# Will this change to a Trainium2 kernel pass its check?

The kernel runs 3 model parts in a row (dinov, qwen, clip) on the 8 cores of one Trainium2 chip. It is written with Tile and Bass and kept as a source tree under src/, which a build step joins into one file. The check builds it, runs it in the instruction-level simulator with the race detector on, and compares the outputs with a reference. The source before the change passes.

## The change

~~~diff
--- a/src/clip/plan.py
+++ b/src/clip/plan.py
@@ -32,6 +32,6 @@
     landing = streams(2560, 1920, "a") | streams(2560, 1920, "b") | streams(1280, 960, "c")
     p.row("qwen.wgate2", "start:rest", **landing, hid_b=2560, x_out=(640, 3), rowmax=(32, 8))
     p.row("qwen.orecv", "last:rest", w_q=7680)
-    p.banks(0, "start:rest", warm=1, t=(1, 2), mm=(1, 3), s=(1, 2))
+    p.banks(0, "start:rest", t=(1, 2), mm=(1, 3), s=(1, 2))
     return p
 
--- a/src/common/arena.py
+++ b/src/common/arena.py
@@ -1,6 +1,6 @@
 import math
 from concourse import mybir
-from src.common.names import P
+from src.common.names import F32, P
 STAGES = (
     "ln1", "attend", "oproj", "gates", "gates2", "down",
     "chains", "passes", "last",
@@ -68,6 +68,8 @@
         return self._tile(self.arena.sbuf, self.plan.sbuf, 1, slot, shape, dtype, name)
     def bank(self, slot, shape, dtype, name=None):
         return self._tile(self.arena.psum, self.plan.psum, BANK_BYTES, slot, shape, dtype, name)
+    def whole(self, slot, dtype=F32, name=None):
+        return self.bank(slot, [P, BANK_BYTES // mybir.dt.size(dtype)], dtype, name)
 class Arena:
     def __init__(self, tc, stack, plans):
         check(plans, "sbuf", END)
--- a/src/common/layer.py
+++ b/src/common/layer.py
@@ -31,7 +31,7 @@
 class Layer:
     def __init__(self, tc, tiles, exchange, stream, consts, ins, out):
         self.tc, self.nc, self.ins, self.out = tc, tc.nc, ins, out
-        self.tile, self.bank = tiles.tile, tiles.bank
+        self.tile, self.bank, self.whole = tiles.tile, tiles.bank, tiles.whole
         self.exchange, self.stream, self.counters = exchange, stream, stream.counters
         self.consts = consts
         self.ident, self.ident_f, self.ones, self.ones_f = consts.ident, consts.ident_f, consts.ones, consts.ones_f
--- a/src/dinov/down.py
+++ b/src/dinov/down.py
@@ -1,5 +1,5 @@
 from src.common.matmul import copy_out, sums, turns
-from src.common.names import ALU, BF16, F32, P
+from src.common.names import ALU, BF16, P
 from src.dinov.config import DH, FT, G, TG, TH, TL
 from src.dinov.loads import DR
 NDR = 2 * FT // DR
@@ -44,7 +44,7 @@
     for i, half in halves:
         item = todo[i][1]
         if half == 0:
-            accs[i] = k.bank("down", [P, 512], F32)[:, 0 : item[2].stop - item[2].start]
+            accs[i] = k.whole("down")[:, 0 : item[2].stop - item[2].start]
         first = down(k, item, accs[i], half)
         if half == 0:
             k.stream.passed(("down", i), first)
--- a/src/dinov/gate_up.py
+++ b/src/dinov/gate_up.py
@@ -64,7 +64,7 @@
     nc.vector.tensor_tensor(out=k.x2h[:, 1], in0=k.x2h[:, 1], in1=bias, op=ALU.add)
 def by_groups(k):
     A, B = range(CORES), range(CORES, CORES + CORES // 2)
-    bank = lambda i: k.bank(f"b{i}", [P, 512], F32)
+    bank = lambda i: k.whole(f"b{i}")
     y = [[(bank(0), 0), (bank(1), 7)], [(bank(2), 0), (bank(3), 7)]]
     st = [bank(4), bank(5)]
     oproj(k, y[0], 0, A)
@@ -102,7 +102,7 @@
 def all_at_once(k):
     for f in range(SPLIT, FT):
         i = 2 * (f % 4)
-        gate_up_tile(k, f, [0, 1, 2, 3], [k.bank(f"b{b}", [P, 512], F32) for b in (i, i + 1)])
+        gate_up_tile(k, f, [0, 1, 2, 3], [k.whole(f"b{b}") for b in (i, i + 1)])
         if f % FPC == FPC - 1:
             send_hidden(k, f + 1 - FPC, f + 1)
         if f == FT - 2:
--- a/src/dinov/project.py
+++ b/src/dinov/project.py
@@ -1,5 +1,5 @@
 from src.common.matmul import copy_out, sums
-from src.common.names import F32, P
+from src.common.names import P
 from src.dinov.config import (
     BIAS_K01, BIAS_Q01, BIAS_QK2, COL_K01, COL_Q01, COL_QK2, COL_V, E, HD, KT, NC, chunk_at,
 )
@@ -8,7 +8,7 @@
     BIAS = {"q01": BIAS_Q01, "k01": BIAS_K01, "qk2": BIAS_QK2}
     def __init__(self, k, what, c, peer):
         self.k, self.what, self.tok = k, what, chunk_at(c, peer)
-        self.acc = k.bank(f"p{what}", [P, 512], F32)[:, 0 : self.tok.stop - self.tok.start]
+        self.acc = k.whole(f"p{what}")[:, 0 : self.tok.stop - self.tok.start]
         at, h = self.COLS[what], (k.h_peer if peer else k.h_own)[c]
         sums(k.nc, self.acc, [(k.w_qkv[:, j, at : at + P], h[:, j, :]) for j in range(KT)])
     def store(self):
@@ -27,7 +27,7 @@
 class EarlyV:
     def __init__(self, k, t):
         self.k, self.t = k, t
-        self.acc = k.bank("pq01" if t % 2 else "pk01", [P, 512], F32)[:, 0:HD]
+        self.acc = k.whole("pq01" if t % 2 else "pk01")[:, 0:HD]
     def run(self, js):
         pairs = [(self.k.h_own[self.t][:, j, :], self.k.w_qkv[:, j, COL_V:]) for j in js]
         sums(self.k.nc, self.acc, pairs, first=js[0] == 0, last=js[-1] == KT - 1)
--- a/src/dinov/stages.py
+++ b/src/dinov/stages.py
@@ -14,7 +14,7 @@
     k.exp_ring = [k.tile(f"exp{i}", [P, 2, UB * P], BF16) for i in range(RING)]
     k.score_ps = [k.bank(f"score{i}", [P, 2, 512], F32) for i in range(2)]
     k.acc_ps = k.bank("acc", [P, 3, 512], F32)
-    k.side_ps = k.bank("side", [P, 512], F32)
+    k.side_ps = k.whole("side")
     exact_attention(k)
     attention_section(k)
     k.exchange.broadcast(k.gotA[:], k.mixA[:], rearrange=ALL_TO_ALL)
--- a/src/dinov/start.py
+++ b/src/dinov/start.py
@@ -52,7 +52,7 @@
         self.raw_q, self.raw_k, self.raw_v = k.raw_q[:], k.raw_k[:], k.raw_v[:]
         self.sq = {n: k.tile(f"sq_{n}", [P, T], BF16) for n in ("q01", "k01", "qk2")}
         self.own_bias = lambda i, a, b: k.bias_row[:, i, a:b]
-        self.bank = lambda slot: k.bank(slot, [P, 512], F32)
+        self.bank = lambda slot: k.whole(slot)
         self.chunks = []
     def warm(self, n):
         warm(self.k.nc, self.bank("pq01")[:], self.k.zeros[:, 0:P], self.k.zeros[:], n)
--- a/src/qwen/attention.py
+++ b/src/qwen/attention.py
@@ -39,7 +39,7 @@
         nc.vector.tensor_scalar_mul(p[:, :self.keys], p[:, :self.keys], top[:, 2:3])
     def turn(self, r):
         cx, nc, full = self.cx, self.cx.nc, self.full
-        view = cx.room(f"ps_p{self.l}_{self.ch}_{r}", BF16, 2, self.l, self.ch)[:].rearrange("p (b r) -> p b r", r=P)
+        view = cx.room(f"ps_p{self.l}_{self.ch}_{r}", BF16, self.l, self.ch)[:].rearrange("p (b r) -> p b r", r=P)
         turned(nc, cx.ident, view, self.p[r][:], self.blocks)
         rows = slice(r * RP, (r + 1) * RP)
         copy_out(nc.scalar, self.pT[:, :full, rows], view[:, :full, :RP])
@@ -57,7 +57,7 @@
     sx.score(1)
     yield 164 * n, 0
     first = ch * (CT // P)
-    ps = cx.room(f"ps_vT{l}_{ch}", BF16, 2, l, ch)
+    ps = cx.room(f"ps_vT{l}_{ch}", BF16, l, ch)
     for b, (at, size) in enumerate(blocks[first:]):
         turns(nc, cx.ident, [(ps[:size, b * E:(b + 1) * E], cx.vT[:, at:at + size])])
     sx.normalize(0)
@@ -76,7 +76,7 @@
             sx.normalize(r + 1)
         heat(cx, HEAT_TURN)
         yield 164 * n + 61 * len(blocks), 250 + 250 * n if r + 1 < RT else 600
-    ps = cx.room(f"ps_mix{l}_{ch}", F32, 4, l, ch)
+    ps = cx.room(f"ps_mix{l}_{ch}", F32, l, ch)
     sums(nc, ps[:, :ROWS], [(cx.v[:size, b, :], sx.pT[:size, b, :]) for b, (at, size) in enumerate(blocks)])
     mix = cx.tile("mix", [P, HQ, PT], BF16, f"mix{l}_{ch}")
     copy_out(nc.scalar, mix[:].rearrange("p h t -> p (h t)"), ps[:, :ROWS])
@@ -90,7 +90,7 @@
     x = cx.x[ch]
     for i in range(2):
         ks = slice(i * 6, (i + 1) * 6)
-        ps = cx.room(f"ps_o{l}_{ch}_{i}", F32, 4, l, ch)
+        ps = cx.room(f"ps_o{l}_{ch}_{i}", F32, l, ch)
         for m in range(6):
             sums(nc, ps[:, m * PT:(m + 1) * PT], [(w[i][:, h, m * P:(m + 1) * P], mix[:, h, :]) for h in range(HQ)])
         view = ps[:, :6 * PT].rearrange("p (m t) -> p m t", t=PT)
--- a/src/qwen/config.py
+++ b/src/qwen/config.py
@@ -23,8 +23,8 @@
         self.turn = 0
         for name in ("h1", "qT", "mix", "h2", "hid", "h1in", "h2in", "orecv", "yin", "split"):
             setattr(self, name, {})
-    def room(self, name, dt, size, l, ch):
-        return self.bank("f" if self.early and l == ch == 0 else "m", [P, 2048 // size], dt, name)
+    def room(self, name, dtype, l, ch):
+        return self.whole("f" if self.early and l == ch == 0 else "m", dtype, name)
 def input_shard_spec():
     return {
         "w_q": (None, None, "hbm"),
--- a/src/qwen/ffn.py
+++ b/src/qwen/ffn.py
@@ -29,7 +29,7 @@
     for m, which, part in order:
         n, cols = fw(m), tile_cols(cx, l, which, m)
         if part == 0:
-            banks[m, which] = cx.bank("f", [P, 512], F32, f"ps_{which}{l}_{ch}_{m}")
+            banks[m, which] = cx.whole("f", name=f"ps_{which}{l}_{ch}_{m}")
         ps = banks[m, which][:n, :CT]
         ks = range(part * QUANTUM, (part + 1) * QUANTUM)
         mms = sums(nc, ps, [(cols(k), h2(k)) for k in ks], first=part == 0, last=part == parts[-1])
@@ -54,7 +54,7 @@
                 solo_down_tile(cx, l, ch, m, send[:, :, m - lo, :], send)
                 yield FT * 164, 0
                 continue
-            ps = cx.bank("f", [P, 512], F32, f"ps_y{l}_{ch}_{m}")
+            ps = cx.whole("f", name=f"ps_y{l}_{ch}_{m}")
             mms = sums(nc, ps[:, :CT], down_pairs(w, hid, m, range(0, 4)), last=False)
             passed(cx, ("d", l, ch, m), mms[0])
             yield 4 * 164, 0
@@ -90,7 +90,7 @@
     sum_piece(cx, ch, i, recv, out=xb[:].rearrange("p m t -> p (m t)"))
     yield 0, 0 if ch and hi == KT else 2000
     yield Need("out link")
-    ps = cx.room(f"ps_out{ch}_{i}", BF16, 2, 1, ch)
+    ps = cx.room(f"ps_out{ch}_{i}", BF16, 1, ch)
     turns(nc, cx.ident, [(ps[:OT, m * P:(m + 1) * P], xb[:, m, :]) for m in range(hi - lo)])
     rows = cx.tile("rows", [OT, (hi - lo) * P], BF16, f"rows{ch}_{i}")
     copy_out(nc.scalar, rows[:], ps[:OT, :(hi - lo) * P])
@@ -106,7 +106,7 @@
     for m in range(FT):
         n = fw(m)
         th = cx.tile("th", [P, CT], F32)
-        banks = [cx.bank("f", [P, 512], F32, f"ps_{which}{l}_{ch}_{m}") for which in ("gate", "up")]
+        banks = [cx.whole("f", name=f"ps_{which}{l}_{ch}_{m}") for which in ("gate", "up")]
         gate, up = (bank[:n, :CT] for bank in banks)
         summed, bent, out = counts(cx)
         act, dve = Waits(nc.scalar), Waits(nc.vector)
@@ -129,7 +129,7 @@
 def solo_down_tile(cx, l, ch, m, dst, send):
     nc, w, hid = cx.nc, cx.weights["down", l], cx.hid[ch]
     summed, _, out = counts(cx)
-    ps = cx.bank("f", [P, 512], F32, f"ps_y{l}_{ch}_{m}")
+    ps = cx.whole("f", name=f"ps_y{l}_{ch}_{m}")
     add_up = lambda: sums(nc, ps[:, :CT], down_pairs(w, hid, m, range(FT)))[-1]
     step = (add_up, nc.scalar, lambda: copy_out(nc.scalar, dst, to_owners(ps), scale=0.5))
     relay(cx.tc, f"down{l}_{ch}_{m}", summed, out, [step], reads=[hid, w[m // 3]], writes=[ps, send])
--- a/src/qwen/norm.py
+++ b/src/qwen/norm.py
@@ -17,7 +17,7 @@
     dg = cx.tile("rdiag", [OT, OT], F32, name + "_d")
     nc.vector.tensor_scalar_mul(dg[:], cx.ident_f[:OT, :OT], r[:, 1:2])
     yield 0, 1500
-    ps = cx.room(name + "_b", F32, 4, 1, 0)
+    ps = cx.room(name + "_b", F32, 1, 0)
     sums(nc, ps[:, :OT], [(cx.ones_f[:OT], dg[:])])
     yield 100, 300
     return ps[:, :OT]
@@ -28,7 +28,7 @@
     r = cx.tile("r0", [PT, 4], F32, f"r0_{ch}")
     nc.scalar.activation(out=sq[:], in_=xin[:], func=ACTF.Square, accum_out=r[:, 0:1])
     powers(nc, [(r[:, 2:3], -0.5), (r[:, 3:4], 0.5)], r[:, 0:1], r[:, 1:2], cx.eps[:PT], scale=1.0 / D)
-    xps = cx.room(f"ps_x{ch}", BF16, 2, 0, 0)
+    xps = cx.room(f"ps_x{ch}", BF16, 0, 0)
     turns(nc, cx.ident, [(xps[:, k * PT:(k + 1) * PT], xin[:, k:D:KT]) for k in range(KT)])
     view = xps[:, :KT * PT].rearrange("p (k t) -> p k t", t=PT)
     h1 = cx.tile("h1", [P, KT, PT], BF16, f"h1_0_{ch}")
@@ -38,7 +38,7 @@
     tables = cx.tile("tab", [P, 3, PT], F32, f"tab{ch}")
     inv = cx.tile("inv", [P, PT], BF16, f"inv{ch}")
     def finish():
-        ps = cx.room(f"ps_r{ch}", F32, 4, 0, 0)
+        ps = cx.room(f"ps_r{ch}", F32, 0, 0)
         for i in (1, 0):
             column = r[:, 2 + i:3 + i].to_broadcast([PT, P])
             sums(nc, ps[:, i * PT:(i + 1) * PT], [(column, cx.ident_f[0:PT, 0:PT])])
@@ -49,7 +49,7 @@
     bias = {name: (cx.brow[:, i * E:(i + 1) * E], inv[:]) for i, name in enumerate(order)}
     cx.h1[ch] = SimpleNamespace(at=lambda k: h1[:, k, :], rstd=tables[:, 2], tables=tables, bias=bias, finish=finish)
 def residual(cx, ch):
-    ps = cx.room(f"ps_res{ch}", BF16, 2, 0, 0)
+    ps = cx.room(f"ps_res{ch}", BF16, 0, 0)
     turns(cx.nc, cx.ident, [(ps[:, k * OT:(k + 1) * OT], cx.xin[ch][:OT, k * P:(k + 1) * P]) for k in range(KT)])
     copy_out(cx.nc.scalar, cx.x[ch][:].rearrange("p k t -> p (k t)"), ps[:, :KT * OT])
     yield 400, 0
@@ -58,7 +58,7 @@
     sq = cx.tile("osend", [P, KT, OT], BF16, name + "_sq")
     nc.scalar.activation(out=sq[:], in_=x[:], func=ACTF.Square)
     yield 0, 800
-    ps = cx.room(name + "_ps", F32, 4, 0 if by_table else 1, 0)
+    ps = cx.room(name + "_ps", F32, 0 if by_table else 1, 0)
     if by_table:
         column_sums(nc, ps[:, :OT], cx.ones, sq[:])
         r = rstd_by_table(cx, name, ps[:, :OT], OT)
--- a/src/qwen/qkv.py
+++ b/src/qwen/qkv.py
@@ -21,7 +21,7 @@
     nc.vector.tensor_tensor(out=out, in0=a[:], in1=b[:], op=ALU.add)
 def keys_values(cx, l, ch):
     nc, h1 = cx.nc, cx.h1[ch]
-    ps = [cx.room(f"ps_{what}{l}_{ch}", F32, 4, l, ch)[:, :PT] for what in "kv"]
+    ps = [cx.room(f"ps_{what}{l}_{ch}", F32, l, ch)[:, :PT] for what in "kv"]
     own = slice(ch * CT, ch * CT + PT)
     for i, what in enumerate("kv"):
         w, = cx.weights[what, l]
@@ -44,7 +44,7 @@
     qT = cx.tile("qT", [P, HQ, PT], BF16, f"qT{l}_{ch}")
     cx.qT[ch] = qT[:].rearrange("p h t -> p (h t)")
     for part in range(2):
-        ps = cx.room(f"ps_q{l}_{ch}_{part}", F32, 4, l, ch)
+        ps = cx.room(f"ps_q{l}_{ch}_{part}", F32, l, ch)
         acc = lambda i: ps[:, i * PT:(i + 1) * PT]
         for half in range(2):
             for k in range(half * 6, half * 6 + 6):
--- a/src/qwen/stages.py
+++ b/src/qwen/stages.py
@@ -1,7 +1,7 @@
 from src.common.driver import Need, PeDriver
 from src.common.exchange import Block
 from src.common.matmul import warm
-from src.common.names import BF16, CORES, ENG, F32, P
+from src.common.names import BF16, CORES, ENG, P
 from src.common.rows import Handover
 from src.qwen import loads, start
 from src.qwen.attention import attention, project
@@ -56,14 +56,14 @@
         elif ch == 0:
             yield Need("h2", *steps[i + 1])
             cx.outbound.open(y_landing(cx, *steps[i + 1]))
-            cx.at_last()
+            cx.stream.passed("last pass", None)
             drv.post("out link")
 def after(event, gen):
     yield Need(*event)
     yield from gen
 def heat(cx, n, cols=512):
     if cx.early and n:
-        junk = cx.bank("f", [P, 512], F32, f"junk{cx.nc.next_id()}")
+        junk = cx.whole("f", name=f"junk{cx.nc.next_id()}")
         warm(cx.nc, junk[:, :cols], cx.ones[:], cx.ones[:, 0:1].to_broadcast([P, cols]), n)
 def ahead(*parts):
     cx = Qwen(*parts)
@@ -71,8 +71,8 @@
     cx.stream.plan(loads.plan(cx))
     start.ahead(cx)
     return cx, Handover(cx.exchange, [t[:] for t in cx.xin], start.token_rows(cx))
-def run(cx, outbound, at_last):
-    cx.outbound, cx.at_last = outbound, at_last
+def run(cx, outbound):
+    cx.outbound = outbound
     with cx.tc.manual_schedule(engines={ENG.PE, ENG.Activation, ENG.DVE, ENG.Pool}):
         first, second = (chain_landing(cx, 0, ch, pair=False) for ch in range(CHUNKS))
         cx.exchange.open(first + second)
--- a/src/qwen/start.py
+++ b/src/qwen/start.py
@@ -61,14 +61,14 @@
     load_vectors(cx)
 def gain_columns(cx):
     gains = 2 * LAYERS * KT
-    ps = cx.room("ps_prm", BF16, 2, 0, 1)
+    ps = cx.room("ps_prm", BF16, 0, 1)
     cx.vec.turn(cx.nc, ps, cx.ident, gains)
     copy_out(cx.nc.vector, cx.vec.cols[:], ps[:, :gains])
 def rope_tables(cx):
     nc, half = cx.nc, E // 2
     both = cx.cs[:].rearrange("p c (i j) e -> p c i j e", i=2)
     copy_out(nc.vector, both[:, :, :, 1], both[:, :, :, 0])
-    ps = cx.room("ps_rope", BF16, 2, 0, 1)
+    ps = cx.room("ps_rope", BF16, 0, 1)
     view = ps[:, :2 * CHUNKS * PT].rearrange("p (c i t) -> p c i t", c=CHUNKS, i=2)
     src = lambda ch, i: cx.cs[:, ch, 2 * i:2 * i + 2, :].rearrange("p a e -> p (a e)")
     turns(nc, cx.ident, [(view[:, ch, i], src(ch, i)) for ch in range(CHUNKS) for i in range(2)])
--- a/src/schedule.py
+++ b/src/schedule.py
@@ -28,8 +28,9 @@
         first = dinov.start(*of("dinov"))
         second, to_second = qwen.ahead(*of("qwen"))
         dinov.finish(first, Outbound(to_second, images[0]))
+        third, to_third = clip.ahead(*of("clip"))
         stream.plan({("g", 0, 1, 1 + i): [store] for i, store in enumerate(images[0].stores(8))})
-        third, to_third = clip.ahead(*of("clip"))
-        qwen.run(second, Outbound(to_third, images[1]), lambda: clip.beside(third))
+        stream.plan({"last pass": [lambda _: clip.beside(third)]})
+        qwen.run(second, Outbound(to_third, images[1]))
         clip.run(third, images[1].stores(4))
 
~~~

## Review

The diff drops the warm bank from clip's PSUM row, routes bank tiles through a new whole helper, and moves clip.ahead before stream.plan with clip.beside planned under a "last pass" key. Where are these keys and the beside function defined?

~~~text
$ grep -rnE 'last pass|beside|at_last|\.passed\(|def passed|stream\.plan|def plan|"warm"|\bwarm\b' src
src/qwen/stages.py:3:from src.common.matmul import warm
src/qwen/stages.py:59:            cx.at_last()
src/qwen/stages.py:67:        warm(cx.nc, junk[:, :cols], cx.ones[:], cx.ones[:, 0:1].to_broadcast([P, cols]), n)
src/qwen/stages.py:71:    cx.stream.plan(loads.plan(cx))
src/qwen/stages.py:74:def run(cx, outbound, at_last):
src/qwen/stages.py:75:    cx.outbound, cx.at_last = outbound, at_last
src/qwen/plan.py:2:def plan(before):
src/qwen/loads.py:31:def plan(cx):
src/qwen/loads.py:44:def passed(cx, anchor, inst):
src/qwen/loads.py:45:    cx.stream.passed(anchor, inst)
src/schedule.py:31:        stream.plan({("g", 0, 1, 1 + i): [store] for i, store in enumerate(images[0].stores(8))})
src/schedule.py:33:        qwen.run(second, Outbound(to_third, images[1]), lambda: clip.beside(third))
src/common/layer.py:4:def plan():
src/common/stream.py:26:    def plan(self, jobs):
src/common/stream.py:29:    def passed(self, anchor, inst):
src/common/matmul.py:18:def warm(nc, out, weights, moving, count):
src/common/planner.py:20:        self.busy, self.end, self.warm = 0.0, 0.0, False
src/common/planner.py:23:        self.warm = self.warm and self.busy >= self.LOW
src/common/planner.py:24:        took = cost if self.warm else cost * self.SLOW
src/common/planner.py:27:        self.warm = self.warm or self.busy > self.HIGH
src/clip/stages.py:9:from src.clip.start import beside_last, first_norm, first_residual, spread_first_gains, spread_vectors, token_rows
src/clip/stages.py:60:def beside(k):
src/clip/stages.py:61:    beside_last(k)
src/clip/stages.py:62:    k.stream.plan(first_loads(k))
src/clip/start.py:42:def beside_last(k):
src/clip/plan.py:2:def plan(before):
src/clip/plan.py:35:    p.banks(0, "start:rest", warm=1, t=(1, 2), mm=(1, 3), s=(1, 2))
src/clip/attention.py:2:from src.clip.qkv import beside
src/clip/attention.py:119:            beside(k, copy_out(nc.vector, dst, src, bias=bias[half]), k.planner.mark)
src/clip/qkv.py:27:def beside(k, later, earlier):
src/clip/qkv.py:54:        beside(k, upper, lower)
src/dinov/stages.py:25:    k.stream.plan(loads.plan(k))
src/dinov/stages.py:29:    k.stream.passed("exchanged", attention(k))
src/dinov/down.py:50:            k.stream.passed(("down", i), first)
src/dinov/start.py:2:from src.common.matmul import spread, warm
src/dinov/start.py:57:    def warm(self, n):
src/dinov/start.py:58:        warm(self.k.nc, self.bank("pq01")[:], self.k.zeros[:, 0:P], self.k.zeros[:], n)
src/dinov/start.py:61:        self.warm(WARM)
src/dinov/start.py:64:        self.warm(2)
src/dinov/plan.py:2:def plan(before):
(46 lines in all)
~~~

The grep placed stream.plan and stream.passed at lines 26 and 29 of src/common/stream.py, and clip.beside, which itself plans jobs, at line 60 of src/clip/stages.py; at most 40 of 46 lines were printed. What do plan and passed do when a job plans further jobs or receives None?

~~~text
$ cat -n src/common/stream.py | sed -n '1,70p'
1	from src.common.names import BF16, ENG, P
2	from src.common.sync import Section, follow
3	LANES = 12
4	def by_tile(w):
5	    return w.rearrange("(k p) n -> p k n", p=P)
6	def by_partition(w):
7	    return w.rearrange("(p k) n -> p k n", p=P)
8	def in_parts(tile, src, count):
9	    return [(tile[:, k : k + count], src[:, k : k + count]) for k in range(0, src.shape[1], count)]
10	class Load:
11	    def __init__(self, make, window):
12	        self.make, self.window = make, window
13	def onto(tile, parts, window=None):
14	    return Load(lambda: (tile, parts), window)
15	def weight(layer, key, slot, shape, parts, window=4):
16	    def make():
17	        tiles = layer.weights.setdefault(key, [])
18	        tiles.append(layer.tile(slot, shape, BF16, "_".join(map(str, ("w", *key, len(tiles))))))
19	        return tiles[-1], parts(tiles[-1])
20	    return Load(make, window)
21	class Stream:
22	    def __init__(self, tc, counters):
23	        self.tc, self.counters = tc, counters
24	        self.sections = []
25	        self.waiting = {}
26	    def plan(self, jobs):
27	        for anchor, some in jobs.items():
28	            self.waiting.setdefault(anchor, []).extend(some)
29	    def passed(self, anchor, inst):
30	        for job in self.waiting.pop(anchor, ()):
31	            self.issue(job, inst) if isinstance(job, Load) else job(inst)
32	    def small(self, out, in_, queue=ENG.SP):
33	        nc = self.tc.nc
34	        engine = {ENG.SP: nc.sync, ENG.Activation: nc.scalar, ENG.Pool: nc.gpsimd}[queue]
35	        return engine.dma_start(out=out, in_=in_)
36	    def issue(self, load, after=None):
37	        tile, parts = load.make()
38	        lane = self.counters.count(f"weights{len(self.sections) % LANES}")
39	        with Section(self.tc, f"load{len(self.sections)}") as section:
40	            for out, in_ in parts:
41	                lane.mark(self.tc.nc.sync.dma_start(out=out, in_=in_), by=16)
42	            section.finished(lane, lane.n, tile)
43	        behind = [] if after is None else [after]
44	        if load.window:
45	            behind += self.sections[-load.window :][:1] if len(self.sections) >= load.window else []
46	        for earlier in behind:
47	            follow(self.tc, section.body, earlier, "pace the weight stream")
48	        self.sections.append(section.body)
49	        return section.body
~~~

Stream jobs wait in a dict keyed by anchor, and passed pops the key and calls plain jobs with the instruction. The diff shows bank placement through _tile in src/common/arena.py, which the change extends with whole. How are bank slots placed, checked for overlap and released, and how does a missing slot name behave?

~~~text
$ cat -n src/common/arena.py | sed -n '1,80p'
1	import math
2	from concourse import mybir
3	from src.common.names import P
4	STAGES = (
5	    "ln1", "attend", "oproj", "gates", "gates2", "down",
6	    "chains", "passes", "last",
7	    "start", "rest",
8	)
9	BANK_BYTES = 2048
10	SIZES = {
11	    "shared": 1600,
12	    "kept": 12544,
13	    "small": 1376,
14	    "early": 12288,
15	    "queue": 36864,
16	    "late": 38656,
17	    "wide": 72640,
18	    "right": 36864,
19	}
20	AREAS, END = {}, 0
21	for _name, _size in SIZES.items():
22	    AREAS[_name] = END
23	    END += _size
24	class Slot:
25	    def __init__(self, start, size, bufs, life):
26	        first, _, last = life.partition(":")
27	        self.start, self.size, self.bufs, self.end = start, size, bufs, start + size * bufs
28	        self.first, self.last = STAGES.index(first), STAGES.index(last or first)
29	    def meets(self, other):
30	        bytes_meet = self.start < other.end and other.start < self.end
31	        return bytes_meet and self.first <= other.last and other.first <= self.last
32	class Plan:
33	    def __init__(self, layer, before=()):
34	        self.layer, self.sbuf, self.psum = layer, {}, {}
35	        self.places = dict(AREAS)
36	        for plan in before:
37	            self.places |= {f"{plan.layer}.{name}": slot.start for name, slot in plan.sbuf.items()}
38	    def row(self, at, life, **slots):
39	        return self._row(self.sbuf, self.places.get(at, at), life, slots)
40	    def banks(self, at, life, **slots):
41	        return self._row(self.psum, at, life, slots)
42	    def _row(self, space, at, life, slots):
43	        for name, size in slots.items():
44	            assert name not in space, f"{self.layer}: slot {name} is planned twice"
45	            size, bufs = size if isinstance(size, tuple) else (size, 1)
46	            slot = Slot(at, size, bufs, life)
47	            if name != "_":
48	                space[name] = slot
49	                self.places[name] = slot.start
50	            at = slot.end
51	        return at
52	def check(plans, space, end):
53	    slots = [(f"{p.layer}.{name}", s) for p in plans for name, s in getattr(p, space).items()]
54	    for i, (name, s) in enumerate(slots):
55	        assert s.end <= end, f"{space}: {name} ends at {s.end}, behind {end}"
56	        for other, o in slots[:i]:
57	            assert not s.meets(o), f"{space}: {name} ({s.start}-{s.end}) and {other} ({o.start}-{o.end}) meet"
58	class Tiles:
59	    def __init__(self, arena, plan):
60	        self.arena, self.plan = arena, plan
61	    def _tile(self, pool, space, unit, slot, shape, dtype, name):
62	        s = space[slot]
63	        size = math.prod(shape[1:]) * mybir.dt.size(dtype)
64	        assert shape[0] <= P and size <= s.size * unit, f"{self.plan.layer}.{slot}: {shape} needs {size} bytes"
65	        tag = f"{self.plan.layer}_{slot}"
66	        return pool.tile(shape, dtype, name=name or tag, tag=tag, bufs=s.bufs, offset=s.start * unit)
67	    def tile(self, slot, shape, dtype, name=None):
68	        return self._tile(self.arena.sbuf, self.plan.sbuf, 1, slot, shape, dtype, name)
69	    def bank(self, slot, shape, dtype, name=None):
70	        return self._tile(self.arena.psum, self.plan.psum, BANK_BYTES, slot, shape, dtype, name)
71	class Arena:
72	    def __init__(self, tc, stack, plans):
73	        check(plans, "sbuf", END)
74	        check(plans, "psum", 8)
75	        self.sbuf = stack.enter_context(tc.sbuf_pool(name="sbuf", bufs=1, reuse_waits="tile"))
76	        self.psum = stack.enter_context(tc.psum_pool(name="psum", bufs=1, reuse_waits="tile"))
77	        self.layers = {p.layer: Tiles(self, p) for p in plans}
~~~

Clip banks shift from t 1-2, mm 3-5, s 6-7 to t 0-1, mm 2-4, s 5-6. The bank slots of the qwen layer decide which qwen tiles lie under the shifted clip banks. Which banks do f and m of src/qwen/plan.py occupy, and for which stages are they live?

~~~text
$ cat -n src/qwen/plan.py | sed -n '1,70p'
1	from src.common.arena import Plan
2	def plan(before):
3	    p = Plan("qwen", before)
4	    at = p.row(
5	        "kept", "down:passes", mask=3200, kT=1280, vT=1280, v=1280, prm=192, gpk=32, rope=640, pos=64, prows=256
6	    )
7	    at = p.row(at, "down:last", x0=1920, x1=1920)
8	    p.row(
9	        at, "chains:passes", rstd=(160, 2), r0=(32, 2), inv=(160, 2), top=(32, 4), rcol=(32, 2), rdiag=(160, 2),
10	        ropea1=320, ropeb1=320,
11	    )
12	    at = p.row("early", "chains:last", xb=(320, 4))
13	    p.row(at, "chains:passes", sm=(2560, 2), pT=4800, ropea3=960)
14	    at = p.row("queue", "down:passes", wk=3072, wv=3072, wq10=4608, wq11=4608, wq00=4608, wq01=4608)
15	    p.row(at, "down:last", wgate0=6144, wup0=6144)
16	    p.row("wq00", "last", rows=(1024, 8))
17	    at = p.row("late", "chains:last", hid=5760, h2all=(7680, 2), yrecv=7680, ysend=(2560, 2), ysum=2560)
18	    p.row(at, "chains:passes", h2=(960, 2))
19	    at = p.row("wide", "chains:passes", h1=(1920, 2), tab=(960, 2), qT=(960, 2), nrm=1920)
20	    at = p.row(at, "down:passes", wo0=9216, wo1=9216)
21	    at = p.row(at, "passes:last", wd0=6912, wd1=6912, wd2=6912, wd3=6912)
22	    p.row(at, "chains:last", wgate1=6144, wup1=6144, wgate4=2304, wup4=2304)
23	    p.row("wd0", "down:chains", xin0=3072)
24	    p.row("wd1", "down:chains", xin1=3072)
25	    p.row("wd2", "down:chains", sq0=3072, cs=1024)
26	    p.row("wd3", "down:chains", sq1=3072, brow=2048)
27	    at = p.row("right", "chains:last", wgate2=6144, wup2=6144, wgate3=6144, wup3=6144, th=(1280, 2))
28	    p.row(at, "chains:passes", orecv=(960, 2), ropeb3=960, p=(1280, 2), mix=(960, 2), osend=(960, 2))
29	    p.banks(0, "chains:last", f=(1, 4), s=2, m=(1, 2))
30	    return p
~~~

src/clip/plan.py line 35 has warm on bank 0 in stages start to rest, and the first grep did not print its last six lines, so a user of that slot could have been cut. Banks under clip now are 0-1, 2-4 and 5-6 against qwen f 0-3, s 4-5 and m 6-7. Which clip lines request banks?

~~~text
$ grep -rnE 'bank\(|whole|\bwarm\b|F32' src/clip
src/clip/norm.py:4:from src.common.names import ALU, BF16, DIE, F32, P
src/clip/norm.py:14:    norm = ColumnNorm(nc, x[:], tile("ln_x", BF16), tile("ln_c", F32), tile("ln_sq", BF16))
src/clip/norm.py:16:    total = k.bank("t", [P, no], F32)[:]
src/clip/norm.py:21:    total = k.bank("t", [P, no], F32)[:]
src/clip/norm.py:23:    var = k.tile("ln_var", [P, no], F32)[:]
src/clip/norm.py:27:    cg = tile("ln_cg", F32)
src/clip/norm.py:42:    ps = k.bank("t", [P, MT, ch.own], F32)
src/clip/output.py:10:    banks = [k.bank("t", [ch.own, 5 * P], BF16) for _ in range(2)]
src/clip/start.py:5:from src.common.names import BF16, DIE, F32, P
src/clip/start.py:44:    k.keep("mask_run", [P, 512 + P], F32)
src/clip/start.py:61:    raw, cols = k.t["first_raw"], k.keep("first_cols", [P, 2, MT], F32)
src/clip/start.py:69:        ps = k.bank("t", [P, vec.end], BF16)
src/clip/start.py:71:        vec.cols = k.keep(f"vec{number}", [P, vec.end], F32)
src/clip/start.py:74:            copy_out(dve, k.keep("b_k4", [HD, LAYERS], F32)[:], vec.col("b_qk4", 0, LAYERS)[HD:P])
src/clip/start.py:78:    ps = k.bank("t", [P, MT, no], F32)
src/clip/start.py:82:    copy_out(k.nc.scalar, k.keep(f"x_{ch.name}", [P, MT, no], F32)[:], ps[:])
src/clip/start.py:89:    mv = k.tile("fn_mv", [P, 2], F32)[0:n]
src/clip/start.py:90:    row_moments(nc, mv, k.tile("fn_stats", [P, 4, 6], F32)[0:n], rows)
src/clip/start.py:91:    var = k.tile("fn_var", [P, 1], F32)[0:n]
src/clip/start.py:99:        ps = k.bank("mm", [P, n], BF16)
src/clip/exchanges.py:18:    whole = {"k": f"koth{l}_{ch.name}", "v": f"voth{l}_{ch.name}" if ch.n == P else f"v_tail{l}"}
src/clip/exchanges.py:19:    return k.t[whole[which]][:]
src/clip/plan.py:35:    p.banks(0, "start:rest", warm=1, t=(1, 2), mm=(1, 3), s=(1, 2))
src/clip/attention.py:4:from src.common.names import ACTF, ALU, BF16, DIE, F32, P
src/clip/attention.py:32:            main = k.bank("s", [rows, min(self.width, 512)], F32)
src/clip/attention.py:33:            self.banks.append((main, k.bank("s", [rows, self.width - 512], F32) if self.tails else None))
src/clip/attention.py:46:        self.stats = k.tile("rowmax", [P, 4, len(self.groups)], F32)
src/clip/attention.py:51:            sm = k.tile("smask", [P, 640], F32)[0:rows]
src/clip/attention.py:94:    ps = k.bank("t", [P, tiles, cols], BF16)
src/clip/attention.py:109:    out = k.bank("mm", [rows, cols], F32)
src/clip/attention.py:142:        ps = k.bank("mm", [P, count, n], F32)
src/clip/ffn.py:4:from src.common.names import ALU, BF16, F32, P
src/clip/ffn.py:19:                ps = k.bank("mm", [P, count, n], F32)
src/clip/ffn.py:27:        z = k.tile("up_z", [P, 512], F32)[:, :cols]
src/clip/ffn.py:28:        t = k.tile("tanh", [P, 512], F32)[:, :cols]
src/clip/ffn.py:48:                    ps = k.bank("mm", [P, count, n], F32)
src/clip/qkv.py:4:from src.common.names import BF16, DIE, F32, P
src/clip/qkv.py:37:    k.ps = k.bank("mm", [rows, n], F32)
src/clip/qkv.py:63:    ps = k.bank("mm", [ch.n, QKV], F32)
~~~

Clip asks for the banks t, mm and s in the printed lines; no request for warm was printed. In the diff the f bank of solo_down_tile is handled by relay at src/qwen/ffn.py, which comes from the common sync helpers named in src/common/stream.py. How do Section and relay record the readers and writers of a tile?

~~~text
$ cat -n src/common/sync.py | sed -n '1,80p'
1	from concourse import mybir
2	SYNC = mybir.DependencyInfo(mybir.DependencyClass.Sync, mybir.DependencyReason.DATA)
3	def instruction(x):
4	    return x if isinstance(x, mybir.Instruction) else x.ins
5	def follow(tc, later, earlier, reason):
6	    tc.add_manual_dep(instruction(later), instruction(earlier).name, SYNC, reason=reason)
7	def apart(tc, later, earlier, reason):
8	    tc.declare_no_dep(instruction(later), instruction(earlier), reason=reason)
9	class Count:
10	    def __init__(self, sem):
11	        self.sem, self.n = sem, 0
12	    def mark(self, inst, by=1):
13	        inst.then_inc(self.sem, by)
14	        self.n += by
15	        return self.n
16	class Counters:
17	    def __init__(self, tc):
18	        self.tc, self.sems = tc, {}
19	    def count(self, name):
20	        if name not in self.sems:
21	            self.sems[name] = self.tc.alloc_semaphore(name)
22	        return Count(self.sems[name])
23	class Waits:
24	    def __init__(self, engine):
25	        self.engine, self.seen = engine, {}
26	    def reach(self, count, n):
27	        if n > self.seen.get(count, 0):
28	            self.engine.wait_ge(count.sem, n)
29	            self.seen[count] = n
30	class Section:
31	    def __init__(self, tc, name):
32	        self.done = {}
33	        self.guard = tc.tile_critical(name=name, done=self.done)
34	    def __enter__(self):
35	        self.body = self.guard.__enter__()
36	        return self
37	    def __exit__(self, *error):
38	        return self.guard.__exit__(*error)
39	    def finished(self, count, n, *tiles):
40	        self.done.setdefault((count.sem, n), []).extend(t[:] for t in tiles)
41	def relay(tc, name, made, taken, steps, reads, writes):
42	    waits = {}
43	    with Section(tc, name) as body:
44	        for make, _, _ in steps:
45	            made.mark(make())
46	        for i, (_, engine, take) in enumerate(steps):
47	            waits.setdefault(id(engine), Waits(engine)).reach(made, i + 1)
48	            taken.mark(take())
49	        body.finished(made, made.n, *reads)
50	        body.finished(taken, taken.n, *writes)
~~~

src/common/arena.py lines 75-76 open both pools with reuse_waits set to tile, its line 66 places tiles at fixed offsets by tag, and src/common/sync.py line 33 hands done to tile_critical. What do the documents say about tile reuse waits, buffer strides, tile_critical and semaphores named in done?

~~~text
$ grep -rnE 'reuse_waits|tile_critical|done=|bufs.*offset|offset.*bufs|manual_schedule' docs
(library or docs, not printed)
~~~

The docs grep pointed to docs/trainium-docs/programming-models/02-tile.md lines 48-89 for offsets and reuse. What stride do the slots of a tag with bufs take, and does a tile await older tiles on its bytes?

~~~text
$ cat -n docs/trainium-docs/programming-models/02-tile.md | sed -n '40,95p'
(library or docs, not printed)
~~~

The same docs grep pointed to docs/trainium-docs/programming-models/02-tile.md lines 135-160 for the done semaphores that relay and Section in src/common/sync.py pass on. Who waits when a bank listed in done is overwritten, and how are reused semaphores kept apart?

~~~text
$ cat -n docs/trainium-docs/programming-models/02-tile.md | sed -n '134,198p'
(library or docs, not printed)
~~~

The diff shows the banks of solo_gate_up in src/qwen/ffn.py, but not the end of its section. Are both gate and up banks, and all of the last f banks, named in finished on lines 120 to 140?

~~~text
$ cat -n src/qwen/ffn.py | sed -n '117,150p'
117	            act.reach(summed, 1)
118	            bent.mark(tanh(nc, th[:n], gate, 1.0))
119	            dve.reach(bent, 1)
120	            out.mark(twice_gated(nc, th[:n], th[:n], gate))
121	            dve.reach(out, 1)
122	            dve.reach(summed, 2)
123	            out.mark(nc.vector.tensor_tensor(out=hid[:n, m, :], in0=th[:n], in1=up, op=ALU.mult))
124	            body.finished(summed, 2, cx.weights["gate", l][m // 2], cx.weights["up", l][m // 2], gathered)
125	            body.finished(bent, 1)
126	            body.finished(out, 2, *banks, th, hid)
127	        passed(cx, ("g", l, ch, m), body.body)
128	        yield 2 * KT * 164, 0
129	def solo_down_tile(cx, l, ch, m, dst, send):
130	    nc, w, hid = cx.nc, cx.weights["down", l], cx.hid[ch]
131	    summed, _, out = counts(cx)
132	    ps = cx.bank("f", [P, 512], F32, f"ps_y{l}_{ch}_{m}")
133	    add_up = lambda: sums(nc, ps[:, :CT], down_pairs(w, hid, m, range(FT)))[-1]
134	    step = (add_up, nc.scalar, lambda: copy_out(nc.scalar, dst, to_owners(ps), scale=0.5))
135	    relay(cx.tc, f"down{l}_{ch}_{m}", summed, out, [step], reads=[hid, w[m // 3]], writes=[ps, send])
~~~

finished at ffn.py 126 and relay list every solo f bank, and by 02-tile.md line 48 the first write of a tile placed by offset is held until tiles written before it on the same bytes have seen their last use; by line 153 code behind a section with done that depends on its use of a listed tile is held until the listed value. The diff also removes the F32 import from dinov/down.py and dinov/project.py and rewrites dinov banks through whole. At which lines is the name F32 used in these, so that a removed import leaves no use behind?

~~~text
$ grep -rnE '^.*\bF32\b' src/dinov
src/dinov/stages.py:3:from src.common.names import BF16, CORES, ENG, F32, P
src/dinov/stages.py:15:    k.score_ps = [k.bank(f"score{i}", [P, 2, 512], F32) for i in range(2)]
src/dinov/stages.py:16:    k.acc_ps = k.bank("acc", [P, 3, 512], F32)
src/dinov/stages.py:17:    k.side_ps = k.bank("side", [P, 512], F32)
src/dinov/stages.py:26:    k.x2 = k.tile("x2", [P, KT, TL], F32)
src/dinov/down.py:2:from src.common.names import ALU, BF16, F32, P
src/dinov/down.py:47:            accs[i] = k.bank("down", [P, 512], F32)[:, 0 : item[2].stop - item[2].start]
src/dinov/start.py:3:from src.common.names import ALU, BF16, F32, P
src/dinov/start.py:26:    k.inv = k.tile("inv", [P, 2 * NT], F32)
src/dinov/start.py:35:    k.bias_qkv = k.tile("bias_qkv", [P, 5], F32)
src/dinov/start.py:55:        self.bank = lambda slot: k.bank(slot, [P, 512], F32)
src/dinov/project.py:2:from src.common.names import F32, P
src/dinov/project.py:11:        self.acc = k.bank(f"p{what}", [P, 512], F32)[:, 0 : self.tok.stop - self.tok.start]
src/dinov/project.py:30:        self.acc = k.bank("pq01" if t % 2 else "pk01", [P, 512], F32)[:, 0:HD]
src/dinov/guard.py:3:from src.common.names import ALU, AXIS, BF16, F32, I32, P
src/dinov/guard.py:13:    k.safe = k.tile("safe", [P, 4], F32)
src/dinov/guard.py:14:    k.scale = k.tile("scale", [P, 2], F32)
src/dinov/guard.py:15:    k.top = k.tile("top", [P, 6], F32)
src/dinov/guard.py:16:    k.judge_tmp = k.tile("judge_tmp", [P, 32], F32)
src/dinov/guard.py:53:    column = lambda name: k.tile(name, [P, 1], F32)[:]
src/dinov/guard.py:98:            unsafe = k.tile("x_unsafe", [P, 1], F32)
src/dinov/loads.py:2:from src.common.names import BF16, CORES, ENG, F32, P
src/dinov/loads.py:61:    k.ga = k.tile("ga", [P, KT], F32)
src/dinov/loads.py:69:    k.vec_cols = k.tile("vec", [P, k.vec.end + k.ffn_vec.end], F32)
src/dinov/loads.py:71:    k.bo_ls = k.tile("bo_ls", [P, KT], F32)
src/dinov/ln1.py:2:from src.common.names import BF16, F32, P
src/dinov/ln1.py:27:        self.stats = k.tile("stats", [P, 3, 6], F32)[0 : self.n]
src/dinov/ln1.py:28:        self.mv = k.tile("mv", [P, 2], F32)[0 : self.n]
src/dinov/ln1.py:29:        self.rstd = k.tile("rstd", [P, 1], F32)[0 : self.n]
src/dinov/gate_up.py:4:from src.common.names import ACTF, ALU, BF16, CORES, F32, P
src/dinov/gate_up.py:13:    k.x2h = k.tile("x2h", [P, 2, KH, TL], F32)
src/dinov/gate_up.py:27:    act = k.tile("act", [P, 2 * TL], F32)
src/dinov/gate_up.py:67:    bank = lambda i: k.bank(f"b{i}", [P, 512], F32)
src/dinov/gate_up.py:105:        gate_up_tile(k, f, [0, 1, 2, 3], [k.bank(f"b{b}", [P, 512], F32) for b in (i, i + 1)])
src/dinov/oproj.py:2:from src.common.names import ALU, BF16, CORES, F32, P
src/dinov/oproj.py:37:    c = k.tile("c", [P, KT, TG], F32)[:]
src/dinov/oproj.py:45:    rstd = k.tile("rstd2", [P, TG], F32)[:]
~~~

Within src/dinov the listing shows no F32 use in down.py or project.py outside the replaced lines. Does src/qwen/stages.py, which loses the import too, use F32 outside its import and the replaced line in heat?

~~~text
$ grep -rnE '\bF32\b|at_last|last pass|manual_schedule|exchange\.|clip' src/qwen/stages.py
4:from src.common.names import BF16, CORES, ENG, F32, P
38:    drv, link = cx.drv, cx.exchange.open
45:        cx.exchange.settle()
59:            cx.at_last()
66:        junk = cx.bank("f", [P, 512], F32, f"junk{cx.nc.next_id()}")
74:def run(cx, outbound, at_last):
75:    cx.outbound, cx.at_last = outbound, at_last
76:    with cx.tc.manual_schedule(engines={ENG.PE, ENG.Activation, ENG.DVE, ENG.Pool}):
78:        cx.exchange.open(first + second)
~~~

That grep shows F32 in src/qwen/stages.py at lines 4 and 66 only, and line 66 is replaced, so the removed import leaves no use there. The body of the Clip constructor and of first_loads was not read and stays open with small weight. Does the changed kernel build, run without a race and match the reference?

## Verdict

1. The change removes clip's warm bank, routes full banks through whole, moves clip.ahead before stream.plan and hangs clip.beside on "last pass".
2. Banks: the grep of src/clip shows warm only in plan.py 35. Clip t, mm, s move from 1-2, 3-5, 6-7 to 0-1, 2-4, 5-6, over qwen f 0-3, s 4-5, m 6-7 (qwen/plan.py 29). Stages last and start do not meet, so arena.py's check accepts.
3. Lost wait: the weightiest risk is t over the last f tiles, whose users stand in sections. ffn.py 126 and relay's line 50 in sync.py list those banks as finished; for tiles placed by offset, Tile holds a tile's first write until tiles written before it on the same bytes have seen their last use (02-tile.md 48).
4. Counts: the semaphores of the solo sections gain at most other waiters; for a semaphore listed in done, Tile raises the body's own waits by what was counted before entry and holds an increment back until the count of the section before is reached (02-tile.md 157).
5. Cycles: the new bank waits point back to qwen instructions traced earlier; clip's own rotation keeps its depths 2, 3, 2.
6. Job: passed pops the key and calls the lambda with None, which ignores it (stream.py 29-31), at the same place as at_last.
7. Reorder: Clip's constructor was not read: open, likely harmless since plan issues nothing.
8. Names and shapes: whole gives 512 F32 or 1024 BF16 columns as before, and no F32 use remains where its import goes.

Forecast: passes.

## The check

~~~text
tile_stack_dinov_qwen_clip.py: 49 modules, 3301 lines
Relative error of output 0 in the simulator: 2.994e-03
Relative error of output 1 in the simulator: 5.936e-03
Relative error of output 2 in the simulator: 6.081e-03
1 passed
~~~

## What the pass rests on

The changed kernel passed, with the relative errors printed. Among its f banks, those of solo_down_tile rest on the value that relay lists for ps at src/qwen/ffn.py line 135. Does the simulator's race detector report accesses that lack an order, or accesses that overlap in simulated time?

~~~text
$ grep -rnE 'class RaceCondition|RaceCondition\(|vector_clock|happens.before|race_detect' lib/concourse
(library or docs, not printed)
~~~

A patch of ffn.py line 135 affects the banks of solo_down_tile, whose count of tiles and pieces was not printed. How many tiles and pieces does the last pass have, and does the relay call stand once, so that a bank is met again within the pass?

~~~text
$ grep -rnE 'PIECES =|KT =|KT, |relay\(|solo_down_tile\(|^FT|FIRST_WAIT =' src/qwen
src/qwen/stages.py:8:from src.qwen.config import CHUNKS, KT, LAYERS, OT, Qwen
src/qwen/stages.py:15:    cx.orecv[ch] = cx.tile("orecv", [P, KT, OT], BF16, f"orecv{l}_{ch}")
src/qwen/stages.py:19:        cx.h1in[ch] = cx.tile("h1", [P, 2, KT, OT], BF16, f"h1_{l}_{ch}")
src/qwen/norm.py:6:from src.qwen.config import D, E, HQ, KT, OT, PT
src/qwen/norm.py:34:    h1 = cx.tile("h1", [P, KT, PT], BF16, f"h1_0_{ch}")
src/qwen/norm.py:58:    sq = cx.tile("osend", [P, KT, OT], BF16, name + "_sq")
src/qwen/norm.py:71:    t = cx.tile("nrm", [P, KT, OT], F32)
src/qwen/norm.py:77:    scaled(cx, h1[:, 0], cx.x[ch], r, cx.vec.col("g_a", l * KT, KT), slice(0, KT))
src/qwen/norm.py:89:        scaled(cx, h2[:, i], cx.x[ch], r, cx.vec.col("g_m", l * KT, KT), slice(i * KT // n, (i + 1) * KT // n))
src/qwen/norm.py:91:    cx.h2[ch] = lambda k: every[:, k * n // KT, :, k % (KT // n), :]
src/qwen/config.py:4:KT = D // P
src/qwen/config.py:13:FT = 9
src/qwen/start.py:7:from src.qwen.config import CHUNKS, CT, D, E, HQ, KT, LAYERS, NEG, OT, PT, RP, RT, T
src/qwen/start.py:27:    cx.x = [cx.tile(f"x{ch}", [P, KT, OT], F32) for ch in range(CHUNKS)]
src/qwen/attention.py:6:from src.qwen.config import CHUNKS, CT, E, HQ, KT, NEG, OT, PT, ROWS, RP, RT, SCALE, T
src/qwen/attention.py:88:    send = cx.tile("osend", [P, KT, OT], BF16, f"osend{l}_{ch}")
src/qwen/ffn.py:7:from src.qwen.config import CT, FT, KT, LAYERS, NEXT_D, OT, fw
src/qwen/ffn.py:9:FIRST_WAIT = 7000
src/qwen/ffn.py:11:PIECES = ((0, 4), (4, 8), (8, 10), (10, 12))
src/qwen/ffn.py:54:                solo_down_tile(cx, l, ch, m, send[:, :, m - lo, :], send)
src/qwen/ffn.py:129:def solo_down_tile(cx, l, ch, m, dst, send):
src/qwen/ffn.py:135:    relay(cx.tc, f"down{l}_{ch}_{m}", summed, out, [step], reads=[hid, w[m // 3]], writes=[ps, send])
src/qwen/loads.py:9:    return [weight(cx, (i, l), f"w{i}", [P, KT, E], parts(f"w_{i}"), WINDOW[l]) for i in "kv"]
src/qwen/loads.py:22:        shape = [P, KT, cols.stop - cols.start]
src/qwen/qkv.py:3:from src.qwen.config import CT, E, HQ, KT, PT
~~~

Those lines show a RaceCondition class but not how it judges time; they do show twelve down tiles in PIECES at ffn.py line 11, and one relay call at line 135; src/qwen/plan.py line 29, printed earlier, gives f four slots. Does the kernel still pass if the PSUM tile is finished at the summed value instead of at out?

The value at which relay in src/qwen/ffn.py line 135 finishes ps guards each f bank of solo_down_tile until ACT has copied the sum out of it, for later qwen tiles and for the clip tiles t and mm that the change places on banks 0-1 and 2-4. With ps listed at summed, the next writer of a bank waits for the PE sum and no longer for the ACT read. With four slots and twelve down tiles the bank is met again within the pass, so a matmul likely has no order against the copy.

~~~diff
--- a/src/qwen/ffn.py
+++ b/src/qwen/ffn.py
@@ -132,5 +132,5 @@
     ps = cx.whole("f", name=f"ps_y{l}_{ch}_{m}")
     add_up = lambda: sums(nc, ps[:, :CT], down_pairs(w, hid, m, range(FT)))[-1]
     step = (add_up, nc.scalar, lambda: copy_out(nc.scalar, dst, to_owners(ps), scale=0.5))
-    relay(cx.tc, f"down{l}_{ch}_{m}", summed, out, [step], reads=[hid, w[m // 3]], writes=[ps, send])
+    relay(cx.tc, f"down{l}_{ch}_{m}", summed, out, [step], reads=[hid, w[m // 3], ps], writes=[send])
 
~~~

The build succeeds, and the race detector raises RaceCondition on an f bank ps_y1_1_*, between the ACT copy of solo_down_tile and a later PE matmul into the same bank.

~~~text
tile_stack_dinov_qwen_clip.py: 49 modules, 3301 lines
E   concourse.bass_interp.WorkerRaceCondition: Worker process crashed during simulation: 1 (exit code 1), 2 (exit code 1), 3 (exit code 1), 4 (exit code 1), 5 (exit code 1), 6 (exit code 1), 7 (exit code 1), 8 (exit code 1)
E   Worker 1 raised bass_rust.PsumBankConflict: PSUM bank conflict (core 0): PE WRITE(ps_y1_1_2_25213) and the earlier Activation READ(ps_y1_1_0_25181) both use PSUM bank 3, partitions 0-31, and nothing orders them: the earlier instruction is Activation instruction #308 and engine PE is only synchronized with Activation instructions through #307. Two engines may not access one 2048-byte PSUM bank within the same 32-partition quadrant at the same time, reads included and whether or not their bytes overlap (here partitions 0-127 on Activation and 0-127 on PE): the bank is one single-ported RAM per partition and the hardware does not arbitrate. On trn2 the NEFF runs to completion and NRT reports TRAINIUM_NC_ERROR_TYPE_PSUM_COLLISION (NRT_EXEC_COMPLETED_WITH_ERR, code 1004), a colliding read can return corrupted data and a colliding Activation or DVE write is mostly dropped; measured for every pairing of a PE write, an Activation read or write and a DVE read or write in one block, clean across quadrants and across banks. Order the two with a semaphore wait, or put them on different banks
E   Prior Instruction I-25194 : ACT Activation wait:S[DMAHOSTGEN3_88]>=192 out=[dt.bfloat16@ysend1_1_0_25180_set:[[1280, 128], [160, 8], [1, 40]]] in=[dt.float32@ps_y1_1_0_25181_set:[[512, 128], [1, 320]], 0, 0.5, 0] func=ActivationFunctionType.Copy  update:S[solo2_out]++1 layer=timed_kernel
E   Current Instruction I-25216 :  PE Matmult wait:S[solo2_summed]>=5 out=[dt.float32@ps_y1_1_2_25213_set:[[512, 128], [1, 320]]] in=[dt.bfloat16@hid1_1_22970_set:[[2880, 128], [1, 320]], dt.bfloat16@w_down_1_0_22200_set+256:[[3456, 128], [1, 128]]] start_tensor_calc=True stop_tensor_calc=False tile_size=(128, 128) tile_position=(0, 0)  layer=timed_kernel
E   Prior READ AP: PhysicalAccessPattern(ap=[[512, 128], [1, 320]], offset=0, dtype=dt.float32, dynamic_ap_info=None, memref='ps_y1_1_0_25181', memsetref='ps_y1_1_0_25181_set', shape_register=None, bass_ap=None)
E   Current WRITE AP: PhysicalAccessPattern(ap=[[512, 128], [1, 320]], offset=0, dtype=dt.float32, dynamic_ap_info=None, memref='ps_y1_1_2_25213', memsetref='ps_y1_1_2_25213_set', shape_register=None, bass_ap=None)
E   Prior Instruction Traceback:
E     File "test_sim_stack_dinov_qwen_clip.py", line 1161, in test_tile_stack_dinov_qwen_clip
E       _rtest()
E     File "test_sim_stack_dinov_qwen_clip.py", line 867, in test_tile_stack_dinov_qwen_clip
E       _ret = tile_stack_dinov_qwen_clip_kernel(tc, ins, outs)
E     File "src/main.py:9, in tile_stack_dinov_qwen_clip_kernel
E       schedule__run(tc, ins, outs)
E     File "src/schedule.py:34, in schedule__run
E       qwen_stages__run(second, common_rows__Outbound(to_third, images[1]))
E     File "src/qwen/stages.py:83, in qwen_stages__run
E       cx.drv.run()
E     File "src/common/driver.py:16, in run
E       self.advance(stream)
E     File "src/common/driver.py:39, in advance
E       step = next(stream.gen)
E     File "src/qwen/stages.py:51, in qwen_stages__main
E       yield from qwen_ffn__down(cx, l, ch, solo)
E     File "src/qwen/ffn.py:54, in qwen_ffn__down
E       qwen_ffn__solo_down_tile(cx, l, ch, m, send[:, :, m - lo, :], send)
E     File "src/qwen/ffn.py:135, in qwen_ffn__solo_down_tile
E       common_sync__relay(cx.tc, f"down{l}_{ch}_{m}", summed, out, [step], reads=[hid, w[m // 3], ps], writes=[send])
E     File "src/common/sync.py:48, in common_sync__relay
E       taken.mark(take())
E     File "src/qwen/ffn.py:134, in <lambda>
E       step = (add_up, nc.scalar, lambda: common_matmul__copy_out(nc.scalar, dst, qwen_ffn__to_owners(ps), scale=0.5))
E     File "src/common/matmul.py:27, in common_matmul__copy_out
E       return engine.activation(dst, src, common_names__ACTF.Copy, scale=scale)
E   Current Instruction Traceback:
E     File "test_sim_stack_dinov_qwen_clip.py", line 1161, in test_tile_stack_dinov_qwen_clip
E       _rtest()
E     File "test_sim_stack_dinov_qwen_clip.py", line 867, in test_tile_stack_dinov_qwen_clip
E       _ret = tile_stack_dinov_qwen_clip_kernel(tc, ins, outs)
E     File "src/main.py:9, in tile_stack_dinov_qwen_clip_kernel
E       schedule__run(tc, ins, outs)
...
E       add_up = lambda: common_matmul__sums(nc, ps[:, :qwen_config__CT], qwen_ffn__down_pairs(w, hid, m, range(qwen_config__FT)))[-1]
E     File "src/common/matmul.py:10, in common_matmul__sums
E       nc.tensor.matmul(out, lhsT, rhs, start=first and i == 0, stop=last and i == len(pairs) - 1, **flags)
E   (The other workers' errors are in this exception's `raised`, and on stderr.)
1 failed
~~~

## Why

The changed kernel passed with clip's t, mm and s on banks 0-1, 2-4 and 5-6. In solo_down_tile of src/qwen/ffn.py, relay finishes the ps_y bank at the out count, which ACT's copy increments. With ps listed at summed instead, the PE matmul into ps_y1_1_2 waited for solo2_summed>=5 and raised PsumBankConflict against the ACT read of ps_y1_1_0 in bank 3, since nothing ordered the two. This conflict lies between two qwen tiles: it bears out the guard at line 135, while no run isolates clip's shifted banks, the helper whole, the moved clip.ahead or the "last pass" job.

In these runs, reuse of solo_down_tile's banks held with ps finished at the count of its ACT reader and failed with ps finished at the count of its PE writer.

Read before the verdict: src/common/stream.py:1-70, src/common/arena.py:1-80, src/qwen/plan.py:1-70, src/common/sync.py:1-80, docs/trainium-docs/programming-models/02-tile.md:40-95, docs/trainium-docs/programming-models/02-tile.md:134-198, src/qwen/ffn.py:117-150.
